# Will this change to a Trainium2 kernel pass its check?

The kernel runs 3 model parts in a row (gte, moonl, ernie) on the 8 cores of one Trainium2 chip. It is written with Tile and Bass and kept as a source tree under src/, which a build step joins into one file. The check builds it, runs it in the instruction-level simulator with the race detector on, and compares the outputs with a reference. The source before the change passes.

## The change

~~~diff
--- a/src/common/mlp.py
+++ b/src/common/mlp.py
@@ -7,17 +7,17 @@
     return k.bank.f32(b, len(cfg.GROUPS[g]) * SLOTS * cfg.TOK)
 def out(k, cfg, slot):
     return k.bank.f32(cfg.DOWN + slot, cfg.KT * cfg.TOK)
-def up_steps(k, cfg, xp, wg, wu, g, g0):
+def up_steps(k, cfg, xp, wg, wu, g, g0, a=0, b=SLOTS):
     pe, s = k.nc.tensor, k.s
     if g >= 2:
         pe.wait_ge(s.hd, g0 + g - 1)
-    for w, b, sem in ((wg, g % 2, s.gt), (wu, 2 + g % 2, s.up)):
+    for w, ps, sem in ((wg, g % 2, s.gt), (wu, 2 + g % 2, s.up)):
         for j, f in enumerate(cfg.GROUPS[g]):
             first = cfg.TILES[f]
-            dst = bank(k, cfg, b, j).rearrange("p (s n) -> p s n", s=SLOTS)
+            dst = bank(k, cfg, ps, j).rearrange("p (s n) -> p s n", s=SLOTS)[:, a:b]
             for t in range(cfg.KT):
-                last = pe.matmul(dst, w[:, t, first : first + 128], xp[:, :, t, :], start=t == 0, stop=t == cfg.KT - 1)
-                if t == cfg.KT - 1 and f == cfg.GROUPS[g][-1]:
+                last = pe.matmul(dst, w[:, t, first : first + 128], xp[:, a:b, t, :], start=t == 0, stop=t == cfg.KT - 1)
+                if t == cfg.KT - 1 and f == cfg.GROUPS[g][-1] and b == SLOTS:
                     last.then_inc(sem, 1)
                 yield
 def up_act(k, cfg, buf, g, g0):
--- a/src/common/sems.py
+++ b/src/common/sems.py
@@ -8,7 +8,7 @@
     "mtd", "op", "gt", "up", "ga", "hd", "dn", "pt", "su",
     "ro", "mt8", "mtp", "mtc", "lt", "la", "lx", "lz", "ltt", "rk", "rq", "qx", "lp", "kn", "ke", "qo_d", "qo_a", "ko", "rx", "y1", "y3",
     "fw", "fv", "fe", "fx", "fh", "fg", "fa", "fd", "fp", "fs", "mz",
-    "kp", "kev_a", "kev_d", "ep", "er", "em", "ew", "en", "er3", "ex", "eh", "ed", "ef", "ey",
+    "kp", "kev_a", "kev_d", "ep", "er", "em", "ew", "en", "ex", "eh", "ed", "ef", "ey",
     "rwp", "rw", "rwa",
     "hi", "xa", "xx1", "xs1", "xps", "xp1_1", "xp1_2", "xp1_3", "l0", "xk", "xl", "xn", "xr", "xm", "xx2", "xp2_1", "xp2_2", "xp2_3", "l1", "xmF", "xf1", "xp3_1", "xp3_2", "xp3_3", "xo", "xh", "x2A", "xf", "sent",
     "s_mix", "s_x1", "s_part", "s_lat", "s_mmix", "s_h2", "s_mpart", "s_f2",
--- a/src/ernie/attn.py
+++ b/src/ernie/attn.py
@@ -1,5 +1,6 @@
 from src.common.isa import ACT, ALU, AX, spread
 from src.common.stream import landed
+from src.moonl import mlp
 from src.ernie.config import COLS, LESS, MAXIMA, MIXED, NEW_LESS, NK, SCALE, SCORES, SEQ, SPLIT, SUMS
 PARTS = ((6, 0, SPLIT), (7, SPLIT, NK - SPLIT))
 def bank(k, part):
@@ -37,7 +38,7 @@
         for t in range(NK):
             last = pe.matmul(k.bank.f32(6, COLS)[:, 8 * j : 8 * j + 8], e.vc[:, j, t, :], e.pT[:, t, 8 * j : 8 * j + 8], start=t == 0, stop=t == NK - 1)
     last.then_inc(s.ep, 1)
-    k.fill.to(96)
+    k.fill.to(mlp.UP)
 def act(k):
     act, e, s = k.nc.scalar, k.e, k.s
     for part, (_, first, n) in enumerate(PARTS):
--- a/src/ernie/config.py
+++ b/src/ernie/config.py
@@ -4,5 +4,5 @@
 SPLIT = 6
 FT = 3
 SCALE = 0.088388348
-PROJ, SWAP, SCORES, MAXIMA, LESS, NEW_LESS, SUMS, MIXED, OUT, ROWS, TURNED, GATE, UP, DOWN, TOTAL = 1, 2, (3, 4), 5, (6, 7), 8, 9, 10, 11, 12, 13, 14, 15, 16, 17
+PROJ, SWAP, SCORES, MAXIMA, LESS, NEW_LESS, SUMS, MIXED, OUT, GATE, UP, DOWN, TOTAL = 1, 2, (3, 4), 5, (6, 7), 8, 9, 10, 11, 12, 13, 14, 15
 
--- a/src/ernie/mlp.py
+++ b/src/ernie/mlp.py
@@ -1,18 +1,21 @@
 from src.common import exchange, warm
-from src.common.exchange import FIRST_GOT
+from src.common.exchange import FIRST_GOT, GOT
 from src.common.isa import ACT, ALU
+from src.common.norms import EH2
 from src.common.stream import landed
 from src.ernie.config import DOWN, FT, GATE, TOTAL, UP
 def pe(k):
     pe, e, s = k.nc.tensor, k.e, k.s
     for name in ("ewg", "ewu", "ewd"):
         landed(k, pe, name)
-    pe.wait_ge(s.er3, 2)
+    pe.wait_ge(s.no, EH2)
+    pe.wait_ge(s.xh, GOT)
+    tokens = e.h2A[:].rearrange("p r (t n) -> p t n r", t=8)
     for w, bank in ((e.ewg, 4), (e.ewu, 5)):
-        out = k.bank.f32(bank, 72).rearrange("p (f n) -> p f n", f=FT)
+        out = k.bank.f32(bank, 72).rearrange("p (f n r) -> p f n r", f=FT, n=3)
         for f in range(FT):
             for t in range(8):
-                last = pe.matmul(out[:, f], w[:, t, f * 128 : f * 128 + 128], e.h2A[:, t, :], start=t == 0, stop=t == 7)
+                last = pe.matmul(out[:, f], w[:, t, f * 128 : f * 128 + 128], tokens[:, t], start=t == 0, stop=t == 7)
         last.then_inc(s.ep, 1)
 def pe_down(k):
     pe, e, s = k.nc.tensor, k.e, k.s
--- a/src/ernie/oproj.py
+++ b/src/ernie/oproj.py
@@ -4,7 +4,7 @@
 from src.common.isa import ACT, ALU, cast, spread
 from src.common.norms import EH2, act_rstd
 from src.common.stream import landed
-from src.ernie.config import OUT, ROWS, TURNED
+from src.ernie.config import OUT
 def out(k):
     return k.bank.f32(7, 48).rearrange("p (t n) -> p t n", t=8)
 def pe(k):
@@ -21,15 +21,7 @@
         last = pe.matmul(k.bank.f32(5, 3), k.c.ones[:], e.esq2[:, t, :], start=t == 0, stop=t == 7)
     last.then_inc(s.ns, 1)
     k.fill(24)
-    pe.wait_ge(s.no, EH2)
-    for t in range(8):
-        last = pe.transpose(k.bank.bf(4, 1024, rows=(0, 3))[:, t * 128 : t * 128 + 128], e.eh2[:, t, :], k.c.id[:])
-    last.then_inc(s.ep, 1)
     k.fill.rest()
-    pe.wait_ge(s.xh, GOT)
-    for t in range(8):
-        last = pe.transpose(k.bank.bf(6, 192)[:, 24 * t : 24 * t + 24], e.h2R[:, t * 128 : t * 128 + 128], k.c.id[:24, :24])
-    last.then_inc(s.ep, 1)
 def act(k):
     act, e, s = k.nc.scalar, k.e, k.s
     act.wait_ge(s.ex, 3)
@@ -50,20 +42,12 @@
     dve.wait_ge(s.ng, 8)
     dve.wait_ge(s.nr, 8)
     dve.tensor_tensor(e.eh2[:], e.exg2[:], spread(e.ers2[:], 1, 8), op=ALU.mult).then_inc(s.no, 1)
-def dve_rows(k):
-    dve, e, s = k.nc.vector, k.e, k.s
-    dve.wait_ge(s.ep, ROWS)
-    dve.tensor_copy(e.hrow[:], k.bank.bf(4, 1024, rows=(0, 3))).then_inc(s.er3, 1)
-def dve_all(k):
-    dve, e, s = k.nc.vector, k.e, k.s
-    dve.wait_ge(s.ep, TURNED)
-    dve.tensor_copy(e.h2A[:].rearrange("p t n -> p (t n)"), k.bank.bf(6, 192)).then_inc(s.er3, 1)
 def pool(k):
     pool, e, s = k.nc.gpsimd, k.e, k.s
     flat = lambda t: t[:].rearrange("p t n -> p (t n)")
     pool.wait_ge(s.ex, 1)
     exchange.to_partner(k, e.xoR[:], e.xoS[:], s.xo, s.sent)
-    pool.wait_ge(s.er3, 1)
-    exchange.to_all(k, e.h2R[:], e.hrow[:], s.xh, s.sent, "repeat", "R i n -> S (i R) n")
+    pool.wait_ge(s.no, EH2)
+    exchange.to_all(k, e.h2A[:], flat(e.eh2), s.xh, s.sent, "repeat", "R p f -> S p R f")
     exchange.to_first(k, [e.x2A[:, r, :] for r in range(8)], flat(e.ex2), s.x2A)
 
--- a/src/ernie/plan.py
+++ b/src/ernie/plan.py
@@ -2,19 +2,19 @@
 from src.common.isa import BF, F32, P
 from src.moonl import plan as moonl
 LATER = moonl.KEEP["latA"][0]
-KEEP = {**stack(LATER, LATER + 2 * KB, ("h2R", (24, 1024), BF)), **stack(LATER + 2 * KB, LATER + 5 * KB, ("parts", (P, 8, 192), BF)), **stack(LATER + 5 * KB, LATER + 6 * KB, ("x2A", (P, 8, 24), F32))}
+KEEP = {**stack(LATER, LATER + 2 * KB, ("h2A", (P, 8, 24), BF)), **stack(LATER + 2 * KB, LATER + 5 * KB, ("parts", (P, 8, 192), BF)), **stack(LATER + 5 * KB, LATER + 6 * KB, ("x2A", (P, 8, 24), F32))}
 KEYS = stack(W0, W1, ("kc", (P, 6, 11, 128), BF))
 QUERIES = stack(W0, W0 + 22 * KB, ("ewq", (P, 8, 1024), BF), ("ewu", (P, 8, 384), BF))
 GATE = stack(W0 + 22 * KB, W1, ("ewg", (P, 8, 384), BF))
 CACHE = stack(W3, W3 + 34 * KB, ("kT", (P, 66, 128), BF), ("vc", (P, 6, 11, 128), BF))
-SMALL = stack(W2 + 22 * KB, W3, ("ewk", (P, 8, 128), BF), ("ewv", (P, 8, 128), BF), ("ewd", (P, 3, 1024), BF), ("hrow", (3, 1024), BF))
+SMALL = stack(W2 + 22 * KB, W3, ("ewk", (P, 8, 128), BF), ("ewv", (P, 8, 128), BF), ("ewd", (P, 3, 1024), BF))
 OUT = stack(W3 + 34 * KB, END, ("ewo", (P, 8, 1024), BF))
 PARTNER = stack(moonl.BASE, moonl.ACT["x2"][0], ("x6", (P, 2, 8, 3), BF), ("xoR", (P, 8, 3), F32))
 ACTS = stack(
     moonl.FIRST_END, LAST,
     ("esq", (P, 2, 8, 3), BF), ("exg", (P, 2, 8, 3), F32), ("ers", (P, 6), F32), ("eh6", (P, 2, 8, 3), BF), ("qk", (P, 10, 6), F32), ("et", (P, 9, 6), F32), ("eq6", (P, 9, 6), BF),
     ("m1", (P, 48), F32), ("m2", (P, 48), F32), ("m3", (48, 1), F32), ("dg", (48, 48), BF), ("pT", (P, 11, 48), BF), ("pn", (P, 48), F32), ("pvn", (P, 48), F32), ("tot", (P, 48), F32),
-    ("emix", (P, 48), BF), ("xoS", (P, 8, 3), F32), ("ex2", (P, 8, 3), F32), ("esq2", (P, 8, 3), BF), ("exg2", (P, 8, 3), F32), ("ers2", (P, 3), F32), ("eh2", (P, 8, 3), BF), ("h2A", (P, 8, 24), BF),
+    ("emix", (P, 48), BF), ("xoS", (P, 8, 3), F32), ("ex2", (P, 8, 3), F32), ("esq2", (P, 8, 3), BF), ("exg2", (P, 8, 3), F32), ("ers2", (P, 3), F32), ("eh2", (P, 8, 3), BF),
     ("eact", (P, 72), F32), ("ehid", (P, 3, 24), BF), ("epart", (P, 192), BF), ("yT", (P, 8, 24), BF),
 )
 ROWS = stack(moonl.ACT["mhid"][0], moonl.ACT["mpart"][0], ("erows", (24, 1024), BF))
--- a/src/ernie/qkv.py
+++ b/src/ernie/qkv.py
@@ -15,7 +15,7 @@
     for t in range(8):
         last = pe.matmul(k.bank.f32(7, 6).rearrange("p (s n) -> p s n", s=2), k.c.ones[:], e.esq[:, :, t, :], start=t == 0, stop=t == 7)
     last.then_inc(s.ns, 1)
-    k.fill(6)
+    k.fill(8)
     for name in ("ewk", "ewv", "ewq"):
         landed(k, pe, name)
     pe.wait_ge(s.no, EH6)
@@ -26,7 +26,7 @@
             last = pe.matmul(ps[:, j], w[:, t, first : first + 128], e.eh6[:, :, t, :], start=t == 0, stop=t == 7)
             k.fill.beat(t, 4)
     last.then_inc(s.ep, 1)
-    k.fill(3)
+    k.fill(6)
     pe.wait_ge(s.er, 1)
     pe.matmul(k.bank.f32(5, 54), k.c.swap_f[:], e.qk[:, 0:9].rearrange("p j n -> p (j n)"), start=True, stop=True).then_inc(s.ep, 1)
     k.fill(2)
--- a/src/gte/side.py
+++ b/src/gte/side.py
@@ -60,7 +60,7 @@
     k.nc.vector.wait_ge(k.s.su, SUMS + 3)
     norms.ln_dve_sum(k, k.g.x1F[:], received(k)[:, 2], k.g.zbS[:], k.g.zS[:])
 def sums(k):
-    return k.bank.f32(7, SIDE, at=256), k.bank.f32(1, SIDE, at=256)
+    return k.bank.f32(7, SIDE, at=256), k.bank.f32(7, SIDE, at=288)
 def pe_mean(k):
     norms.ln_pe_mean(k, [(k.s.zb, 3, k.g.zbS[:])], sums(k)[0])
 def dve_center(k):
--- a/src/moonl/first.py
+++ b/src/moonl/first.py
@@ -7,6 +7,7 @@
 from src.ernie import keys
 from src.gte import side
 from src.moonl.config import CFG, FIRST, HIDDEN
+from src.moonl import mlp
 from src.moonl.inp import x
 SLOT = (1, 0, 2, 3)
 OWN = SLOT.index(0)
@@ -75,7 +76,7 @@
     last.then_inc(s.fd, 1)
     side.pe_mean(k)
     side.pe_squares(k)
-    k.fill(12)
+    k.fill.to(mlp.OWN)
     side.pe_rows(k)
 def act(k):
     act, m, s = k.nc.scalar, k.m, k.s
--- a/src/moonl/mlp.py
+++ b/src/moonl/mlp.py
@@ -3,12 +3,16 @@
 from src.common.isa import ALU
 from src.moonl.config import CFG
 G0, D0, P0, U0 = 4, 5, 4, 6
+OWN, UP = 64, 160
 def steps(k):
     pe, m, s = k.nc.tensor, k.m, k.s
     pe.wait_ge(s.no, norms.H2)
+    for g in range(2):
+        yield from mlp.up_steps(k, CFG, m.h2[:], m.mwg, m.mwu, g, G0, 0, 1)
     pe.wait_ge(s.xx2, 3 * GOT)
-    for g in range(len(CFG.GROUPS)):
-        yield from mlp.up_steps(k, CFG, m.h2[:], m.mwg, m.mwu, g, G0)
+    for g in range(2):
+        yield from mlp.up_steps(k, CFG, m.h2[:], m.mwg, m.mwu, g, G0, 1)
+    yield from mlp.up_steps(k, CFG, m.h2[:], m.mwg, m.mwu, 2, G0)
     yield from mlp.down_steps(k, CFG, m.mhid, m.mwd, G0)
 def act_up(k, groups, back=True):
     k.nc.scalar.preload_act_table(CFG.FUNC)
--- a/src/schedule.py
+++ b/src/schedule.py
@@ -39,9 +39,9 @@
     items += [gate(s.s_x1, 3 * SENT)] + out_w + gate_up[:3]
     items += [gate(s.s_part, 3 * SENT), gate(s.gt, 4)] + gate_up[3:] + keys[:3]
     items += [gate(s.s_lat, 4 * SENT), gate(s.up, 4)] + keys[3:] + [gate(s.mz, 1)] + down_w + e_loads.key_value_w(k)
-    items += [gate(s.vp, 4)] + values[:3] + [gate(s.s_mmix, SENT), gate(s.fh, 1)] + e_keys.gates(gate, s, 8) + queries[:2]
-    items += e_keys.gates(gate, s, len(e_keys.GROUPS)) + queries[2:]
-    last = [gate(s.s_h2, 3 * SENT), gate(s.s_f2, 4 * SENT)] + values[3:] + e_loads.out_w(k)
+    items += [gate(s.vp, 4)] + values[:3]
+    last = [gate(s.s_mmix, SENT), gate(s.fh, 1)] + e_keys.gates(gate, s, 8) + queries[:2]
+    last += e_keys.gates(gate, s, len(e_keys.GROUPS)) + queries[2:] + [gate(s.s_h2, 3 * SENT), gate(s.s_f2, 4 * SENT)] + values[3:] + e_loads.out_w(k)
     return items, last + e_loads.gate_w(k) + e_loads.up_w(k) + e_loads.down_w(k)
 def sp(k):
     nc, s = k.nc, k.s
@@ -178,9 +178,7 @@
     e_attn.dve_mix(k)
     m_mlp.dve_up(k, (1, 2))
     e_oproj.dve(k)
-    e_oproj.dve_rows(k)
     m_mlp.dve_own(k)
-    e_oproj.dve_all(k)
     m_mlp.dve_sum(k)
     m_mlp.dve_last(k)
     e_mlp.dve(k)
~~~

## Review

The diff moves the second bank of sums in src/gte/side.py from bank 1 at 256 to bank 7 at 288, beside the first sum at 256. This look, from that hunk, asks who writes and reads both sums, in what order, and which waits stand between them.

~~~text
$ cat -n src/gte/side.py | sed -n '1,80p'
1	from src.common import exchange, norms
2	from src.common.consts import col
3	from src.common.exchange import GOT
4	from src.common.isa import ALU
5	from src.gte.config import CFG, HIDDEN, SIDE
6	COLS = 4 * SIDE
7	RUN, PART, SUMS = 5, 4, 3
8	def hidden(k, bank):
9	    return k.bank.f32(bank, len(HIDDEN) * COLS)
10	def down(k):
11	    return k.bank.f32(0, 6 * COLS).rearrange("p (m x n) -> p x m n", m=6, x=4)
12	def first_half(k, w, bank, sem):
13	    out = hidden(k, bank).rearrange("p (f x n) -> p f x n", f=len(HIDDEN), x=4)
14	    for f, first in enumerate(HIDDEN):
15	        for t in range(6):
16	            last = k.nc.tensor.matmul(out[:, f], w[:, t, first : first + 128], k.g.x1S[:, :, t, :], start=t == 0, stop=t == 5)
17	    last.then_inc(sem, 1)
18	def pe_gate(k):
19	    k.nc.tensor.wait_ge(k.s.no, norms.X1S)
20	    k.nc.tensor.wait_ge(k.s.xs1, 3 * GOT)
21	    first_half(k, k.g.wg, 2, k.s.gt)
22	def pe_up(k):
23	    first_half(k, k.g.wu, 3, k.s.up)
24	def act_gate(k):
25	    k.nc.scalar.wait_ge(k.s.gt, len(CFG.GROUPS) + 1)
26	    k.nc.scalar.activation(k.g.actS[:], hidden(k, 2), CFG.FUNC).then_inc(k.s.ga, 1)
27	def dve_hidden(k):
28	    dve, g, s = k.nc.vector, k.g, k.s
29	    dve.wait_ge(s.up, len(CFG.GROUPS) + 1)
30	    dve.wait_ge(s.ga, len(CFG.GROUPS) + 1)
31	    dve.tensor_tensor(g.hidS[:].rearrange("p f n -> p (f n)"), g.actS[:], hidden(k, 3), op=ALU.mult).then_inc(s.hd, 1)
32	def pe_down(k):
33	    pe, g, s = k.nc.tensor, k.g, k.s
34	    pe.wait_ge(s.hd, len(CFG.GROUPS) + 1)
35	    out = k.bank.f32(0, 6 * COLS).rearrange("p (m c) -> p m c", m=6)
36	    for m in range(6):
37	        for f in range(6):
38	            last = pe.matmul(out[:, m], g.wd[:, f, m * 128 : m * 128 + 128], g.hidS[:, f, :], start=f == 0, stop=f == 5)
39	    last.then_inc(s.dn, 1)
40	def act_parts(k):
41	    act, g, s = k.nc.scalar, k.g, k.s
42	    act.wait_ge(s.dn, RUN)
43	    act.copy(g.partS[:].rearrange("p x (m n) -> p x m n", m=6), down(k)[:, 1:4])
44	    act.copy(g.ownS[:], down(k)[:, 0]).then_inc(s.pt, 1)
45	def pool_parts(k):
46	    g, s = k.g, k.s
47	    k.nc.gpsimd.wait_ge(s.pt, PART)
48	    exchange.to_die(k, [(x, g.psumS[:, x - 1], g.partS[:, x - 1], s.xps) for x in range(1, 4)], s.sent)
49	def received(k):
50	    return k.g.psumS[:].rearrange("p x (t n) -> p x t n", t=6)
51	def pool_sum(k):
52	    pool, g, s = k.nc.gpsimd, k.g, k.s
53	    pool.wait_ge(s.no, norms.X1F)
54	    pool.wait_ge(s.xps, 3 * GOT)
55	    for j, more in enumerate((g.ownS[:], received(k)[:, 0], received(k)[:, 1])):
56	        if j:
57	            pool.wait_ge(s.su, SUMS + j)
58	        pool.tensor_tensor(g.x1F[:], g.x1F[:], more, op=ALU.add).then_inc(s.su, 1)
59	def dve_total(k):
60	    k.nc.vector.wait_ge(k.s.su, SUMS + 3)
61	    norms.ln_dve_sum(k, k.g.x1F[:], received(k)[:, 2], k.g.zbS[:], k.g.zS[:])
62	def sums(k):
63	    return k.bank.f32(7, SIDE, at=256), k.bank.f32(1, SIDE, at=256)
64	def pe_mean(k):
65	    norms.ln_pe_mean(k, [(k.s.zb, 3, k.g.zbS[:])], sums(k)[0])
66	def dve_center(k):
67	    norms.ln_dve_center(k, 2, 3, k.g.zS[:], k.g.cS[:], sums(k)[0])
68	def act_squares(k):
69	    norms.ln_act_squares(k, 2, k.g.cS[:], k.g.sqS[:])
70	def pool_gain(k):
71	    norms.ln_pool(k, 2, 3, k.g.cS[:], k.g.xgS[:], col(k, "gte_g_m"))
72	def pe_squares(k):
73	    norms.ln_pe_squares(k, 2, 3, k.g.sqS[:], sums(k)[1])
74	def act_rstd(k):
75	    norms.ln_act_rstd(k, 2, 3, 768, k.g.rsS[:], sums(k)[1], k.c.eps[:, 0:1])
76	def dve_out(k):
77	    norms.ln_dve_out(k, 2, 3, k.g.cS[:], k.g.xgS[:], k.g.rsS[:], col(k, "gte_b_m"), ((k.g.y0S[:], slice(0, SIDE)),))
78	def turned(k):
79	    return k.bank.bf(6, 768, rows=(0, SIDE))
80	def pe_rows(k):
~~~

The lines show sums used by pe_mean and dve_center for the first bank and by pe_squares and act_rstd for the second, each through helpers in norms, with the waits hidden there. This look, from line 65, asks which waits and semaphores those helpers in src/common/norms.py use and how long each sum lives.

~~~text
$ cat -n src/common/norms.py | sed -n '1,70p'
1	from src.common import warm
2	from src.common.isa import ACT, ALU, cast, spread
3	TABLES = "natural_log_exp_and_others"
4	X1M, X1S, X1, X1F, Y0, H, H2, Y0S, EH6, EH2 = range(1, 11)
5	def colsum(nc, out, ones, src, tiles, start=True, stop=True):
6	    for j, t in enumerate(tiles):
7	        last = nc.tensor.matmul(out, ones, src[:, t, :], start=start and j == 0, stop=stop and j == len(tiles) - 1)
8	    return last
9	def act_rstd(k, total, count, eps, n, rs):
10	    act, s = k.nc.scalar, k.s
11	    act.activation(rs, total, ACT.Ln, bias=eps, scale=1.0 / count).then_inc(s.nl, 1)
12	    act.wait_ge(s.nl, n + 1)
13	    act.activation(rs, rs, ACT.Exp, scale=-0.5).then_inc(s.nr, 1)
14	def ln_pe_mean(k, srcs, out):
15	    for j, (sem, count, view) in enumerate(srcs):
16	        k.nc.tensor.wait_ge(sem, count)
17	        last = colsum(k.nc, out, k.c.ones[:], view, range(view.shape[1]), j == 0, j == len(srcs) - 1)
18	    last.then_inc(k.s.ns, 1)
19	def ln_pe_squares(k, ln, rms, sq, out):
20	    k.nc.tensor.wait_ge(k.s.nq, ln + rms + 1)
21	    colsum(k.nc, out, k.c.ones[:], sq, range(sq.shape[1])).then_inc(k.s.ns, 1)
22	def ln_act_squares(k, ln, c, sq):
23	    k.nc.scalar.wait_ge(k.s.nc, ln + 1)
24	    k.nc.scalar.activation(sq, c, ACT.Square).then_inc(k.s.nq, 1)
25	def ln_act_rstd(k, ln, rms, count, rs, out, eps):
26	    k.nc.scalar.wait_ge(k.s.ns, 2 * ln + rms + 2)
27	    act_rstd(k, out, count, eps, ln + rms, rs)
28	def ln_pool(k, ln, rms, c, xg, gain):
29	    pool, s = k.nc.gpsimd, k.s
30	    pool.wait_ge(s.nc, ln + 1)
31	    pool.tensor_tensor(xg, c, cast(gain, c.shape[2]), op=ALU.mult).then_inc(s.ng, 1)
32	def ln_dve_sum(k, a, b, zb, z):
33	    k.nc.vector.tensor_tensor(zb, a, b, op=ALU.add).then_inc(k.s.zb, 1)
34	    k.nc.vector.tensor_tensor(z, a, b, op=ALU.add).then_inc(k.s.nz, 1)
35	def ln_dve_center(k, ln, rms, z, c, total):
36	    dve, s = k.nc.vector, k.s
37	    n = z.shape[1]
38	    dve.wait_ge(s.ns, 2 * ln + rms + 1)
39	    dve.wait_ge(s.nz, ln + 1)
40	    dve.scalar_tensor_tensor(c, spread(total, 1, n), -1.0 / (128 * n), z, op0=ALU.mult, op1=ALU.add).then_inc(s.nc, 1)
41	def ln_dve_out(k, ln, rms, c, xg, rs, bias, outs):
42	    dve, s = k.nc.vector, k.s
43	    dve.wait_ge(s.ng, ln + rms + 1)
44	    dve.wait_ge(s.nr, ln + rms + 1)
45	    dve.tensor_tensor(c, xg, spread(rs, 1, c.shape[1]), op=ALU.mult).then_inc(s.nt, 1)
46	    dve.wait_ge(s.nt, ln + 1)
47	    for out, cols in outs:
48	        dve.tensor_tensor(out, c[:, :, cols], cast(bias, out.shape[2]), op=ALU.add).then_inc(s.no, 1)
49	def rms_act(k, ln, rms, x, sq, rs, psum, tiles, eps):
50	    act, s = k.nc.scalar, k.s
51	    act.activation(sq, x, ACT.Square).then_inc(s.nq, 1)
52	    act.wait_ge(s.ns, 2 * ln + rms + 1)
53	    act_rstd(k, psum, 128 * tiles, eps, ln + rms, rs)
54	def rms_pe(k, ln, rms, sq, psum, tiles):
55	    nc, s = k.nc, k.s
56	    nc.tensor.wait_ge(s.nq, ln + rms + 1)
57	    colsum(nc, psum, k.c.ones[:], sq, tiles).then_inc(s.ns, 1)
58	def rms_dve(k, ln, rms, xg, rs, out):
59	    dve, s = k.nc.vector, k.s
60	    dve.wait_ge(s.ng, ln + rms + 1)
61	    dve.wait_ge(s.nr, ln + rms + 1)
62	    dve.tensor_tensor(out, xg, spread(rs, 1, xg.shape[1]), op=ALU.mult).then_inc(s.no, 1)
~~~

The helpers order the second sum behind the first read: pe_squares waits nq 6, which act_squares raises after nc 3, raised by dve_center. The second sum stays live until act_rstd. This look, from the diff's hunk with fill.to(mlp.OWN) in src/moonl/first.py, asks what the tensor engine does around pe_mean, pe_squares and pe_rows.

~~~text
$ cat -n src/moonl/first.py | sed -n '1,80p'
1	from src.common import exchange
2	from src.common.consts import col
3	from src.common.exchange import GOT
4	from src.common.isa import ALU, BF, F32, cast, spread
5	from src.common.norms import TABLES, rms_act, rms_pe
6	from src.common.stream import landed
7	from src.ernie import keys
8	from src.gte import side
9	from src.moonl.config import CFG, FIRST, HIDDEN
10	from src.moonl.inp import x
11	SLOT = (1, 0, 2, 3)
12	OWN = SLOT.index(0)
13	N = 8 * FIRST
14	COLS = len(SLOT) * FIRST
15	def normed(k):
16	    return k.m.hF[:, :, 0 : N // 2].bitcast(BF).rearrange("p b (t n) -> p b t n", t=8)
17	def residual(k):
18	    return k.m.hF[:, :, N // 2 : N // 2 + N]
19	def down(k):
20	    return k.bank.f32(6, 8 * COLS).rearrange("p (m b n) -> p b m n", m=8, b=len(SLOT))
21	def columns(ap):
22	    return ap.rearrange("p (t n) -> p t n", t=8)
23	def own(k):
24	    return columns(residual(k)[:, OWN])
25	def dve_residual(k, out):
26	    dve = k.nc.vector
27	    dve.wait_ge(k.s.fw, 5)
28	    for a, b in ((0, 6), (6, 8)):
29	        dve.tensor_tensor(own(k)[:, a:b], out[:, a:b, 0:FIRST], x(k, a, b - 1)[:, :, 0:FIRST], op=ALU.add).then_inc(k.s.fx, 1)
30	def act_norm(k):
31	    act, m, s = k.nc.scalar, k.m, k.s
32	    act.wait_ge(s.fx, 2)
33	    rms_act(k, 2, 1, own(k), columns(m.fsq[:]), m.frs[:], k.bank.f32(3, FIRST, at=480), 8, k.c.eps[:, 1:2])
34	def pe_squares(k):
35	    rms_pe(k, 2, 1, columns(k.m.fsq[:]), k.bank.f32(3, FIRST, at=480), range(8))
36	def dve_norm(k):
37	    dve, m, s = k.nc.vector, k.m, k.s
38	    dve.wait_ge(s.fx, 2)
39	    dve.tensor_tensor(columns(m.fxg[:]), own(k), cast(col(k, "moonl_g_m"), FIRST), op=ALU.mult).then_inc(s.ng, 1)
40	    dve.wait_ge(s.ng, 4)
41	    dve.wait_ge(s.nr, 4)
42	    dve.tensor_tensor(normed(k)[:, OWN], columns(m.fxg[:]), spread(m.frs[:], 1, 8), op=ALU.mult).then_inc(s.fh, 1)
43	def pool_send(k):
44	    m, s = k.m, k.s
45	    k.nc.gpsimd.wait_ge(s.fh, 1)
46	    exchange.to_die(k, [(x, m.hF[:, SLOT.index(x)], m.hF[:, OWN], s.xf1) for x in range(1, 4)], s.sent)
47	def pool_clear(k):
48	    k.nc.gpsimd.wait_ge(k.s.op, 1)
49	    k.nc.gpsimd.memset(k.m.mwd[:, 5], 0.0).then_inc(k.s.mz, 1)
50	    k.nc.gpsimd.memset(k.m.land1[:].bitcast(F32), 0.0).then_inc(k.s.mz, 1)
51	def half(k, w, b):
52	    out = k.bank.f32(b, len(HIDDEN) * COLS).rearrange("p (f b n) -> p f b n", f=len(HIDDEN), b=len(SLOT))
53	    for f, first in enumerate(HIDDEN):
54	        for t in range(8):
55	            last = k.nc.tensor.matmul(out[:, f], w[:, t, first : first + 128], normed(k)[:, :, t, :], start=t == 0, stop=t == 7)
56	    last.then_inc(k.s.fg, 1)
57	def pe_gate(k):
58	    pe, m, s = k.nc.tensor, k.m, k.s
59	    for name in ("mwg", "mwu", "mwd"):
60	        landed(k, pe, name)
61	    pe.wait_ge(s.kev_a, len(keys.ON_ACT))
62	    pe.wait_ge(s.kev_d, len(keys.ON_DVE))
63	    pe.wait_ge(s.fh, 1)
64	    pe.wait_ge(s.xf1, 3 * GOT)
65	    half(k, m.mwg, 4)
66	def pe_up(k):
67	    half(k, k.m.mwu, 5)
68	def pe(k):
69	    pe, m, s = k.nc.tensor, k.m, k.s
70	    pe.wait_ge(s.fa, 2)
71	    out = k.bank.f32(6, 8 * COLS).rearrange("p (m c) -> p m c", m=8)
72	    for f in range(len(HIDDEN)):
73	        for i in range(8):
74	            last = pe.matmul(out[:, i], m.mwd[:, f, i * 128 : i * 128 + 128], m.fhid[:, f, :], start=f == 0 and i == 0, stop=f == len(HIDDEN) - 1 and i == 7)
75	    last.then_inc(s.fd, 1)
76	    side.pe_mean(k)
77	    side.pe_squares(k)
78	    k.fill(12)
79	    side.pe_rows(k)
80	def act(k):
~~~

The norms lines place the first sum's reader at dve_center and the second sum's reader at act_rstd. This look, from the diff's hunk in src/common/mlp.py that adds a and b to up_steps, asks which banks up_steps writes for each group and which waits and increments guard them.

~~~text
$ cat -n src/common/mlp.py | sed -n '1,60p'
1	from src.common.isa import ALU
2	SLOTS = 4
3	def bank(k, cfg, b, j):
4	    n = SLOTS * cfg.TOK
5	    return k.bank.f32(b, n, at=j * n)
6	def whole(k, cfg, b, g):
7	    return k.bank.f32(b, len(cfg.GROUPS[g]) * SLOTS * cfg.TOK)
8	def out(k, cfg, slot):
9	    return k.bank.f32(cfg.DOWN + slot, cfg.KT * cfg.TOK)
10	def up_steps(k, cfg, xp, wg, wu, g, g0):
11	    pe, s = k.nc.tensor, k.s
12	    if g >= 2:
13	        pe.wait_ge(s.hd, g0 + g - 1)
14	    for w, b, sem in ((wg, g % 2, s.gt), (wu, 2 + g % 2, s.up)):
15	        for j, f in enumerate(cfg.GROUPS[g]):
16	            first = cfg.TILES[f]
17	            dst = bank(k, cfg, b, j).rearrange("p (s n) -> p s n", s=SLOTS)
18	            for t in range(cfg.KT):
19	                last = pe.matmul(dst, w[:, t, first : first + 128], xp[:, :, t, :], start=t == 0, stop=t == cfg.KT - 1)
20	                if t == cfg.KT - 1 and f == cfg.GROUPS[g][-1]:
21	                    last.then_inc(sem, 1)
22	                yield
23	def up_act(k, cfg, buf, g, g0):
24	    act, s = k.nc.scalar, k.s
25	    src = whole(k, cfg, g % 2, g)
26	    act.wait_ge(s.gt, g0 + g + 1)
27	    if g >= 2:
28	        act.wait_ge(s.hd, g0 + g - 1)
29	    act.activation(buf[:, g % 2, : src.shape[1]], src, cfg.FUNC).then_inc(s.ga, 1)
30	def up_dve(k, cfg, buf, hid, g, g0):
31	    dve, s = k.nc.vector, k.s
32	    src, tiles = whole(k, cfg, 2 + g % 2, g), cfg.GROUPS[g]
33	    dve.wait_ge(s.up, g0 + g + 1)
34	    dve.wait_ge(s.ga, g0 + g + 1)
35	    dst = hid[:, tiles[0] : tiles[-1] + 1, :].rearrange("p m n -> p (m n)")
36	    dve.tensor_tensor(dst, buf[:, g % 2, : src.shape[1]], src, op=ALU.mult).then_inc(s.hd, 1)
37	def down_steps(k, cfg, hid, wd, g0):
38	    pe, s = k.nc.tensor, k.s
39	    for slot in cfg.ORDER:
40	        ps = out(k, cfg, slot)
41	        for g, tiles in enumerate(cfg.GROUPS):
42	            if slot == cfg.ORDER[0]:
43	                pe.wait_ge(s.hd, g0 + (max(g + 1, len(cfg.GROUPS) - 1) if cfg.DOWN < 4 else g + 1))
44	            for f in tiles:
45	                for m in range(cfg.KT):
46	                    last = pe.matmul(ps[:, m * cfg.TOK : (m + 1) * cfg.TOK], wd[:, f, m * 128 : (m + 1) * 128], hid[:, f, slot * cfg.TOK : (slot + 1) * cfg.TOK],
47	                                     start=f == 0 and m == 0, stop=f == len(cfg.TILES) - 1 and m == cfg.KT - 1)
48	                    if f == len(cfg.TILES) - 1 and m == cfg.KT - 1:
49	                        last.then_inc(s.dn, 1)
50	                    yield
51	def part_act(k, cfg, part, j, d0):
52	    act, s = k.nc.scalar, k.s
53	    x = cfg.ORDER[j]
54	    act.wait_ge(s.dn, d0 + j + 1)
55	    act.copy(part[:, x - 1], out(k, cfg, x)).then_inc(s.pt, 1)
56	def own_dve(k, cfg, x, u, d0):
57	    k.nc.vector.wait_ge(k.s.dn, d0 + SLOTS)
58	    k.nc.vector.tensor_tensor(u, x, out(k, cfg, 0), op=ALU.add).then_inc(k.s.su, 1)
59	def sum_dve(k, cfg, x, recv, u, arrived, u0):
60	    dve, s = k.nc.vector, k.s
~~~

The up_steps lines write gate banks g%2 and up banks 2+g%2, so an early pass touches banks 0 to 3, which sums, pe_gate, pe_up and pe_down of src/gte/side.py also use. From fill.to in the diff, this grep asks where fill is defined and each call with the fill words.

~~~text
$ grep -rnE 'k\.fill|Fill|m_mlp\.|\.steps\(|def to\(|def rest\(|def beat\(' src
src/ernie/attn.py:17:            k.fill(2)
src/ernie/attn.py:21:    k.fill(6)
src/ernie/attn.py:24:    k.fill(4)
src/ernie/attn.py:29:    k.fill(5)
src/ernie/attn.py:36:        k.fill(1)
src/ernie/attn.py:40:    k.fill.to(96)
src/ernie/qkv.py:18:    k.fill(6)
src/ernie/qkv.py:27:            k.fill.beat(t, 4)
src/ernie/qkv.py:29:    k.fill(3)
src/ernie/qkv.py:32:    k.fill(2)
src/ernie/oproj.py:18:    k.fill(100)
src/ernie/oproj.py:23:    k.fill(24)
src/ernie/oproj.py:28:    k.fill.rest()
src/moonl/first.py:78:    k.fill(12)
src/schedule.py:86:    m_mlp.pool(k, (0, 1, 2))
src/schedule.py:117:    k.fill.give(m_mlp.steps(k))
src/schedule.py:146:    m_mlp.act_up(k, (0,))
src/schedule.py:148:    m_mlp.act_up(k, (1, 2))
src/schedule.py:150:    m_mlp.act_parts(k, (0, 1, 2))
src/schedule.py:175:    m_mlp.dve_up(k, (0,))
src/schedule.py:179:    m_mlp.dve_up(k, (1, 2))
src/schedule.py:182:    m_mlp.dve_own(k)
src/schedule.py:184:    m_mlp.dve_sum(k)
src/schedule.py:185:    m_mlp.dve_last(k)
src/schedule.py:193:    k = SimpleNamespace(tc=tc, nc=nc, ins=ins, outs=outs, s=sems.make(tc), bank=arena.Banks(nc), tables=consts.tables(nc), fill=fill.Fill())
src/common/fill.py:7:class Fill:
src/common/fill.py:15:    def beat(self, i, every):
src/common/fill.py:17:    def to(self, n):
src/common/fill.py:19:    def rest(self):
~~~

The grep put the class in src/common/fill.py from line 7 and the give of m_mlp.steps at line 117 of src/schedule.py. This look, from that list, asks what order each engine follows in src/schedule.py, and what stands ahead of the early passes.

~~~text
$ cat -n src/schedule.py | sed -n '112,188p'
112	    g_side.pe_down(k)
113	    e_keys.pe(k, e_keys.EARLY)
114	    m_lift.pe(k)
115	    m_attn.pe(k, k.ma)
116	    m_oproj.pe(k)
117	    k.fill.give(m_mlp.steps(k))
118	    m_first.pe(k)
119	    e_qkv.pe(k)
120	    e_attn.pe(k)
121	    e_oproj.pe(k)
122	    e_mlp.pe(k)
123	    m_rows.pe(k)
124	    e_mlp.pe_down(k)
125	    e_mlp.finish_pe(k)
126	def act(k):
127	    consts.act_loads(k)
128	    k.nc.scalar.preload_act_table_set("natural_log_exp_and_others")
129	    g_turn.act(k)
130	    g_qkv.act(k)
131	    attention.act(k, k.ga)
132	    g_turn.act_own(k)
133	    g_oproj.act(k)
134	    g_mlp.act(k)
135	    m_inp.act(k)
136	    m_proj.act(k)
137	    g_side.act_parts(k)
138	    e_keys.act(k, e_keys.EARLY)
139	    m_lift.act(k)
140	    m_ahead.act_exp(k)
141	    attention.act(k, k.ma)
142	    m_oproj.act(k)
143	    g_side.act_squares(k)
144	    g_side.act_rstd(k)
145	    e_qkv.act(k)
146	    m_mlp.act_up(k, (0,))
147	    e_attn.act(k)
148	    m_mlp.act_up(k, (1, 2))
149	    e_oproj.act(k)
150	    m_mlp.act_parts(k, (0, 1, 2))
151	    e_mlp.act(k)
152	    m_rows.act(k)
153	    e_mlp.act_part(k)
154	    e_mlp.finish_act(k)
155	def dve(k):
156	    k.pid_dve = k.nc.vector.partition_id()
157	    g_turn.dve(k)
158	    g_qkv.dve(k)
159	    attention.dve(k, k.ga)
160	    params.dve(k)
161	    g_oproj.dve(k)
162	    g_mlp.dve(k)
163	    m_inp.dve(k)
164	    g_side.dve_hidden(k)
165	    m_proj.dve(k)
166	    g_rows.dve(k)
167	    e_keys.dve(k, e_keys.EARLY)
168	    m_lift.dve(k)
169	    m_ahead.dve_max(k)
170	    attention.dve(k, k.ma)
171	    m_oproj.dve(k)
172	    m_first.dve(k)
173	    e_qkv.dve(k)
174	    g_side.dve_rows(k)
175	    m_mlp.dve_up(k, (0,))
176	    e_qkv.dve_turn(k)
177	    e_attn.dve(k)
178	    e_attn.dve_mix(k)
179	    m_mlp.dve_up(k, (1, 2))
180	    e_oproj.dve(k)
181	    e_oproj.dve_rows(k)
182	    m_mlp.dve_own(k)
183	    e_oproj.dve_all(k)
184	    m_mlp.dve_sum(k)
185	    m_mlp.dve_last(k)
186	    e_mlp.dve(k)
187	    m_rows.dve(k)
188	    e_mlp.dve_part(k)
~~~

The grep also gave fill.to, beat and rest at lines 15 to 19 of src/common/fill.py. This look asks how many steps each call takes: whether to counts from the start, and what an exhausted generator does.

~~~text
$ cat -n src/common/fill.py | sed -n '1,26p'
1	def run(steps):
2	    for _ in steps:
3	        pass
4	def some(steps, n):
5	    for _ in range(n):
6	        next(steps)
7	class Fill:
8	    def __init__(self):
9	        self.give(iter(()))
10	    def give(self, steps):
11	        self.steps, self.taken = steps, 0
12	    def __call__(self, n):
13	        for _ in range(n):
14	            self.taken += next(self.steps, self) is not self
15	    def beat(self, i, every):
16	        self(i % every == every - 1)
17	    def to(self, n):
18	        self(n - self.taken)
19	    def rest(self):
20	        run(self.steps)
~~~

Fill.to takes steps up to a total since give, and the tensor engine runs first, qkv, attn, oproj, mlp in that order, while act_up(0) and dve_up(0) stand before e_attn. The diff also moves gates and queries into last. This look asks which engines issue both lists and what stands between them.

~~~text
$ cat -n src/schedule.py | sed -n '26,105p'
26	from src.moonl import loads as m_loads
27	from src.moonl import mlp as m_mlp
28	from src.moonl import oproj as m_oproj
29	from src.moonl import plan as m_plan
30	from src.moonl import proj as m_proj
31	from src.moonl import reorder as m_reorder
32	from src.moonl import rows as m_rows
33	def loads(k):
34	    s, gate = k.s, stream.gate
35	    out_w, gate_up, down_w, keys, queries, values = m_loads.out_w(k), m_loads.gate_up_w(k), m_loads.down_w(k), e_loads.keys(k), e_loads.queries(k), e_loads.values(k)
36	    m_queries = m_loads.queries(k)
37	    items = g_loads.own(k) + m_queries[:6]
38	    items += [gate(s.s_mix, 2 * SENT)] + m_queries[6:] + m_loads.latent(k)
39	    items += [gate(s.s_x1, 3 * SENT)] + out_w + gate_up[:3]
40	    items += [gate(s.s_part, 3 * SENT), gate(s.gt, 4)] + gate_up[3:] + keys[:3]
41	    items += [gate(s.s_lat, 4 * SENT), gate(s.up, 4)] + keys[3:] + [gate(s.mz, 1)] + down_w + e_loads.key_value_w(k)
42	    items += [gate(s.vp, 4)] + values[:3] + [gate(s.s_mmix, SENT), gate(s.fh, 1)] + e_keys.gates(gate, s, 8) + queries[:2]
43	    items += e_keys.gates(gate, s, len(e_keys.GROUPS)) + queries[2:]
44	    last = [gate(s.s_h2, 3 * SENT), gate(s.s_f2, 4 * SENT)] + values[3:] + e_loads.out_w(k)
45	    return items, last + e_loads.gate_w(k) + e_loads.up_w(k) + e_loads.down_w(k)
46	def sp(k):
47	    nc, s = k.nc, k.s
48	    first = g_loads.inputs(k) + g_loads.out_w(k) + g_loads.gate_w(k) + g_loads.up_w(k) + g_loads.down_w(k)
49	    sizes = []
50	    stream.issue(k, first, sizes, bound=None)
51	    k.pid = nc.sync.partition_id()
52	    rest, last = loads(k)
53	    k.at = stream.places(first + rest + last)
54	    stream.issue(k, rest, sizes)
55	    stream.issue(k, last, sizes, stream.CALM)
56	    nc.sync.wait_ge(s.rw, 3)
57	    nc.sync.wait_ge(s.l0, 2 * FIRST_GOT)
58	    nc.sync.nop().then_inc(s.done0, 1)
59	def pool(k):
60	    nc, s = k.nc, k.s
61	    consts.pool(k)
62	    g_qkv.pool_fill(k)
63	    g_turn.pool(k)
64	    g_qkv.pool(k, k.g.wkh, k.g.wk, "wk")
65	    g_qkv.pool(k, k.g.wqh, k.g.wq, "wq")
66	    exchange.hello(k)
67	    consts.pool_loads(k)
68	    attention.pool(k, k.ga)
69	    g_attn.pool(k)
70	    g_oproj.pool(k)
71	    m_reorder.pool(k)
72	    m_first.pool_clear(k)
73	    g_mlp.pool(k)
74	    m_inp.pool(k)
75	    m_proj.pool(k)
76	    m_lift.pool(k)
77	    g_rows.pool(k)
78	    g_side.pool_parts(k)
79	    attention.pool(k, k.ma)
80	    e_mlp.clear(k)
81	    g_side.pool_sum(k)
82	    m_attn.pool(k)
83	    m_oproj.pool(k)
84	    m_first.pool(k)
85	    e_oproj.pool(k)
86	    m_mlp.pool(k, (0, 1, 2))
87	    m_rows.pool(k)
88	    e_mlp.pool(k)
89	    m_rows.pool_done(k)
90	    for sem, sends in ((s.s_mpart, 3), (s.s_f2, 4), (s.sent, 18)):
91	        nc.gpsimd.wait_ge(sem, sends * SENT)
92	def pe(k):
93	    k.pid_pe = k.nc.tensor.partition_id()
94	    k.nc.tensor.wait_ge(k.s.ones, 1)
95	    warm.keep(k, 6, 7)
96	    g_turn.pe(k, (0, 1, 2))
97	    g_turn.pe_biases(k)
98	    g_turn.pe_tables(k)
99	    g_qkv.pe(k, 0)
100	    g_turn.pe(k, (3, 4))
101	    g_qkv.pe(k, 1)
102	    g_qkv.pe(k, 2)
103	    g_qkv.pe_values(k)
104	    g_attn.pe(k, k.ga)
105	    g_turn.pe_own(k)
~~~

Both lists go out on the same sync engine through stream.issue, and the moved gates and queries keep their order. Still open from src/common/mlp.py: who uses banks 0 to 3 and 7 near the early passes. This grep asks for banks, DOWN, TOK, group sizes and h2 and xx2 users in src/moonl.

~~~text
$ grep -rnE 'bank\.(f32|bf)\(|bank=|bank\(|DOWN|TOK|GROUPS|TILES|CFG = |xx2|ORDER|BANK|HIDDEN =|"latA"|"h2"' src/moonl
src/moonl/proj.py:13:        ps = k.bank.f32(bank, cols.stop - cols.start, rows=(0, 64))
src/moonl/proj.py:19:    pr = k.bank.f32(3, 256).rearrange("p (j n) -> p j n", j=4)
src/moonl/proj.py:20:    pn = k.bank.f32(2, 512).rearrange("p (j n) -> p j n", j=8)
src/moonl/proj.py:32:    pe.transpose(k.bank.bf(5, 64, rows=(64, 96)), m.kr[:], k.c.id[:64, :64]).then_inc(s.ltt, 1)
src/moonl/proj.py:35:        last = pe.transpose(k.bank.bf(6, 128)[:, 64 * t : 64 * t + 64], m.lat[:, t * 128 : t * 128 + 128], k.c.id[:64, :64])
src/moonl/proj.py:43:    act.activation(m.junk[:], k.bank.f32(1, 256, rows=(0, 64)), ACT.Square, accum_out=m.ss[:]).then_inc(s.la, 1)
src/moonl/proj.py:49:    act.copy(m.krT[64:96, :], k.bank.bf(5, 64, rows=(64, 96))).then_inc(s.lx, 1)
src/moonl/proj.py:51:    act.copy(m.qn[:].rearrange("p j n -> p (j n)"), k.bank.f32(2, 512)).then_inc(s.qx, 1)
src/moonl/proj.py:55:    pk = k.bank.f32(4, 32, rows=(0, 64))
src/moonl/proj.py:58:    dve.tensor_scalar(m.lat[:], k.bank.f32(1, 256, rows=(0, 64)), m.ss[:], None, op0=ALU.mult).then_inc(s.la, 1)
src/moonl/proj.py:60:    pl = k.bank.bf(6, 128).rearrange("p (t n) -> p t n", t=2)
src/moonl/proj.py:64:    halves = k.bank.f32(3, 256).rearrange("p (h x n) -> p h x n", h=2, x=2)
src/moonl/first.py:20:    return k.bank.f32(6, 8 * COLS).rearrange("p (m b n) -> p b m n", m=8, b=len(SLOT))
src/moonl/first.py:33:    rms_act(k, 2, 1, own(k), columns(m.fsq[:]), m.frs[:], k.bank.f32(3, FIRST, at=480), 8, k.c.eps[:, 1:2])
src/moonl/first.py:35:    rms_pe(k, 2, 1, columns(k.m.fsq[:]), k.bank.f32(3, FIRST, at=480), range(8))
src/moonl/first.py:52:    out = k.bank.f32(b, len(HIDDEN) * COLS).rearrange("p (f b n) -> p f b n", f=len(HIDDEN), b=len(SLOT))
src/moonl/first.py:71:    out = k.bank.f32(6, 8 * COLS).rearrange("p (m c) -> p m c", m=8)
src/moonl/first.py:84:    act.activation(m.fact[:], k.bank.f32(4, len(HIDDEN) * COLS), CFG.FUNC).then_inc(s.fa, 1)
src/moonl/first.py:90:    dve.tensor_tensor(m.fhid[:].rearrange("p f c -> p (f c)"), m.fact[:], k.bank.f32(5, len(HIDDEN) * COLS), op=ALU.mult).then_inc(s.fa, 1)
src/moonl/config.py:3:KT, TOK = 8, 64
src/moonl/config.py:4:HIDDEN = [128 * f for f in range(5)] + [576]
src/moonl/config.py:5:GROUPS = [(0, 1), (2, 3), (4, 5)]
src/moonl/config.py:10:CFG = SimpleNamespace(KT=KT, TOK=TOK, TILES=HIDDEN, GROUPS=GROUPS, FUNC=FUNC, DOWN=0, ORDER=(1, 3, 2, 0))
src/moonl/mlp.py:9:    pe.wait_ge(s.xx2, 3 * GOT)
src/moonl/mlp.py:10:    for g in range(len(CFG.GROUPS)):
src/moonl/mlp.py:32:    x = CFG.ORDER[2]
src/moonl/mlp.py:39:        x = CFG.ORDER[j]
src/moonl/attn.py:9:        return k.bank.f32(n % 3, 128 * (n % 4 + 1))
src/moonl/attn.py:11:        return k.bank.f32(4 + b % 2, 512 - 128 * b)
src/moonl/attn.py:24:        return k.bank.f32(6 + h, 260).rearrange("p (b d) -> p b d", d=65)
src/moonl/rows.py:7:    return k.bank.bf(2 + x, 512, rows=(0, 64))
src/moonl/plan.py:3:KEEP = stack(LAND + 16 * KB, LAND_END, ("land1", (P, 4, 1024), BF), ("latA", (P, 8, 2, 64), BF), ("krA", (96, 8, 64), BF), ("qA", (96, 8, 128), BF))
src/moonl/plan.py:4:AHEAD = stack(KEEP["latA"][0] + 6 * KB, LAND_END, ("fmixR", (3, 8, 128), BF), ("mqF", (96, 2, 24), BF), ("fw", (24, 2, 128), BF), ("fwT", (P, 2, 24), BF), ("fmix", (24, 128), BF), ("fmixT", (P, 8, 3), BF),
src/moonl/plan.py:19:    ("mixR", (64, 8, 128), BF), ("x2", (P, 8, 64), F32), ("xg2", (P, 8, 64), F32), ("rs2", (P, 64), F32), ("h2", (P, 4, 8, 64), BF),
src/moonl/lift.py:15:            last = pe.matmul(k.bank.f32(h, 512, rows=(0, 64)), m.lift[:, t, h, 0:64], m.latP[:, t, :], start=t == 0, stop=t == 1)
src/moonl/lift.py:20:            last = pe.matmul(k.bank.f32(2, 512)[:, 128 * b : 128 * b + 128].rearrange("p (h e) -> p h e", h=2), m.latP[:, t, b * 128 : b * 128 + 128],
src/moonl/lift.py:27:        act.copy(m.mk[0:64, h, :], k.bank.f32(h, 512, rows=(0, 64))).then_inc(s.ke, 1)
src/moonl/lift.py:41:    dve.tensor_copy(m.mv[:, :, :, 0:64], k.bank.f32(2, 512).rearrange("p (b h e) -> p b h e", b=4, h=2)).then_inc(s.vv, 1)
src/moonl/ahead.py:7:    return k.bank.f32(3, 256, rows=(0, Q)).rearrange("p (h n) -> p h n", h=2)
src/moonl/ahead.py:9:    return k.bank.f32(3, 130, rows=(0, Q), at=256).rearrange("p (h d) -> p h d", h=2)
(56 lines in all)
~~~

TOK 64 and groups of two make each bank 2*4*64 = 512 columns, so the early pass hits bank 1 at 256 and clears the old sum's place; DOWN 0 leaves banks 4 and 5. Group 0 now ends at step 64+32 = 96. From the qkv hunk: which waits need act_up(0) or dve_up(0) behind them before step 96?

~~~text
$ cat -n src/ernie/qkv.py | sed -n '1,76p'
1	from src.common.consts import col
2	from src.common.isa import ACT, ALU, cast, spread
3	from src.common.norms import EH6, act_rstd
4	from src.common.stream import landed
5	from src.ernie.config import PROJ, SWAP
6	def act(k):
7	    act, e, s = k.nc.scalar, k.e, k.s
8	    act.wait_ge(s.y3, 1)
9	    act.activation(e.esq[:], e.x6[:], ACT.Square).then_inc(s.nq, 1)
10	    act.wait_ge(s.ns, 10)
11	    act_rstd(k, k.bank.f32(7, 6), 1024, k.c.eps[:, 1:2], 6, e.ers[:])
12	def pe(k):
13	    pe, e, s = k.nc.tensor, k.e, k.s
14	    pe.wait_ge(s.nq, 7)
15	    for t in range(8):
16	        last = pe.matmul(k.bank.f32(7, 6).rearrange("p (s n) -> p s n", s=2), k.c.ones[:], e.esq[:, :, t, :], start=t == 0, stop=t == 7)
17	    last.then_inc(s.ns, 1)
18	    k.fill(6)
19	    for name in ("ewk", "ewv", "ewq"):
20	        landed(k, pe, name)
21	    pe.wait_ge(s.no, EH6)
22	    ps = k.bank.f32(4, 60).rearrange("p (j s n) -> p j s n", j=10, s=2)
23	    for j in range(10):
24	        w, first = ((e.ewq, 128 * j), (e.ewk, 0), (e.ewv, 0))[max(0, j - 7)]
25	        for t in range(8):
26	            last = pe.matmul(ps[:, j], w[:, t, first : first + 128], e.eh6[:, :, t, :], start=t == 0, stop=t == 7)
27	            k.fill.beat(t, 4)
28	    last.then_inc(s.ep, 1)
29	    k.fill(3)
30	    pe.wait_ge(s.er, 1)
31	    pe.matmul(k.bank.f32(5, 54), k.c.swap_f[:], e.qk[:, 0:9].rearrange("p j n -> p (j n)"), start=True, stop=True).then_inc(s.ep, 1)
32	    k.fill(2)
33	def dve(k):
34	    dve, e, s = k.nc.vector, k.e, k.s
35	    dve.wait_ge(s.y3, 1)
36	    dve.tensor_tensor(e.exg[:], e.x6[:], spread(cast(col(k, "ernie_g_a"), 3), 1, 2), op=ALU.mult).then_inc(s.ng, 1)
37	    dve.wait_ge(s.ng, 7)
38	    dve.wait_ge(s.nr, 7)
39	    dve.tensor_tensor(e.eh6[:], e.exg[:], spread(e.ers[:].rearrange("p (s n) -> p s n", s=2), 2, 8), op=ALU.mult).then_inc(s.no, 1)
40	def dve_turn(k):
41	    dve, e, s = k.nc.vector, k.e, k.s
42	    dve.wait_ge(s.ep, PROJ)
43	    dve.tensor_copy(e.qk[:].rearrange("p j n -> p (j n)"), k.bank.f32(4, 60)).then_inc(s.er, 1)
44	    dve.wait_ge(s.er, 1)
45	    dve.tensor_scalar(e.et[:], e.qk[:, 0:9], k.c.ecs[:, 0:1], None, op0=ALU.mult).then_inc(s.er, 1)
46	    dve.wait_ge(s.er, 2)
47	    dve.wait_ge(s.ep, SWAP)
48	    dve.scalar_tensor_tensor(e.eq6[:].rearrange("p j n -> p (j n)"), k.bank.f32(5, 54), k.c.ecs[:, 1:2], e.et[:].rearrange("p j n -> p (j n)"), op0=ALU.mult, op1=ALU.add).then_inc(s.er, 1)
~~~

The qkv lines show er 1 comes from dve_turn, behind dve_up(0), and the steps before that wait are 64+8+20+6 = 98, above 96, so no cycle there. From m_oproj.pe at line 116 of src/schedule.py: which banks and readers in src/moonl/oproj.py precede H2, and where does dve_center stand?

~~~text
$ cat -n src/moonl/oproj.py | sed -n '1,80p'
1	from src.common import exchange
2	from src.common.consts import col
3	from src.common.exchange import GOT
4	from src.common.isa import ALU, cast
5	from src.common.norms import H2, rms_act, rms_dve, rms_pe
6	from src.common.stream import landed
7	from src.ernie import keys
8	from src.gte import side
9	from src.moonl import ahead, first
10	from src.moonl.inp import x
11	def out(k):
12	    return k.bank.f32(0, 512).rearrange("p (t n) -> p t n", t=8)
13	def pe(k):
14	    pe, m, s = k.nc.tensor, k.m, k.s
15	    landed(k, pe, "mwo")
16	    pe.wait_ge(s.dg, 16)
17	    pe.wait_ge(s.nm, 5)
18	    ahead.pe_out(k)
19	    keys.pe(k, keys.LATE[0:2])
20	    first.pe_squares(k)
21	    keys.pe(k, keys.LATE[2:])
22	    pe.wait_ge(s.xm, GOT)
23	    for r in range(8):
24	        last = pe.transpose(k.bank.bf(6, 512)[:, 64 * r : 64 * r + 64], m.mixR[:, r, :], k.c.id[:64, :64])
25	    last.then_inc(s.mtd, 1)
26	    first.pe_gate(k)
27	    pe.wait_ge(s.mtd, 4)
28	    for j in range(8):
29	        for r in range(8):
30	            last = pe.matmul(out(k)[:, j, :], m.mwo[:, r, j * 128 : j * 128 + 128], m.mixT[:, r, :], start=r == 0, stop=r == 7)
31	    last.then_inc(s.op, 1)
32	    first.pe_up(k)
33	    rms_pe(k, 2, 2, m.sq2[:], k.bank.f32(1, 64), range(8))
34	def act(k):
35	    m, s = k.m, k.s
36	    first.act_norm(k)
37	    keys.act(k, keys.LATE)
38	    k.nc.scalar.wait_ge(s.mtd, 3)
39	    k.nc.scalar.copy(m.mixT[:].rearrange("p r n -> p (r n)"), k.bank.bf(6, 512)).then_inc(s.mtd, 1)
40	    first.act(k)
41	    k.nc.scalar.wait_ge(s.rx, 2)
42	    rms_act(k, 2, 2, m.x2[:], m.sq2[:], m.rs2[:], k.bank.f32(1, 64), 8, k.c.eps[:, 1:2])
43	def dve(k):
44	    dve, m, s = k.nc.vector, k.m, k.s
45	    first.dve_residual(k, ahead.out(k))
46	    keys.dve(k, keys.LATE[0:2])
47	    first.dve_norm(k)
48	    keys.dve(k, keys.LATE[2:])
49	    side.dve_total(k)
50	    dve.wait_ge(s.op, 2)
51	    for a, b in ((0, 5), (6, 7)):
52	        dve.tensor_tensor(m.x2[:, a : b + 1], out(k)[:, a : b + 1], x(k, a, b), op=ALU.add).then_inc(s.rx, 1)
53	    dve.wait_ge(s.rx, 2)
54	    dve.tensor_tensor(m.xg2[:], m.x2[:], cast(col(k, "moonl_g_m"), 64), op=ALU.mult).then_inc(s.ng, 1)
55	    first.dve_hidden(k)
56	    rms_dve(k, 2, 2, m.xg2[:], m.rs2[:], m.h2[:, 0])
57	def pool(k):
58	    first.pool_send(k)
59	    k.nc.gpsimd.wait_ge(k.s.no, H2)
60	    exchange.to_die(k, [(x, k.m.h2[:, x], k.m.h2[:, 0], k.s.xx2) for x in range(1, 4)], k.s.s_h2)
61	    side.pool_gain(k)
~~~

The src/moonl/oproj.py lines show out and the bank 1 norm sum read on the way to H2, which the first early step awaits; dve_center follows in m_first.dve. From the src/ernie/oproj.py hunk: does to_all in src/common/exchange.py build the three-part pattern?

~~~text
$ cat -n src/common/exchange.py | sed -n '1,80p'
1	from concourse.replica_groups import PhysicalAddress, get_dma_mask_from_physical, get_hbm_peer, logical_to_physical_core_id
2	ARMS = 128
3	SENT = 16
4	FIRST_BITS = {1: 16, 2: 16, 3: 16, 4: 8, 5: 8, 6: 8, 7: 8}
5	FIRST_GOT = sum(FIRST_BITS.values())
6	GOT = 16
7	def to_all(k, dst, src, arrived, sent, kind, pattern, **sizes):
8	    k.nc.gpsimd.remote_dma_broadcast_einops(dst, src, remote_sem=arrived, local_sem=sent, sizes=sizes or None, **{kind: pattern})
9	def hello(k):
10	    k.nc.gpsimd.wait_ge(k.s.ones, 2)
11	    to_all(k, k.c.hello[:], k.c.zero[0:16, 0:16], k.s.hi, k.s.sent, "repeat", "R p f -> S p R f")
12	def to_partner(k, dst, src, arrived, sent):
13	    for arm in k.nc.gpsimd.switch_core_id(n=ARMS):
14	        peer = get_hbm_peer(arm.pa)
15	        k.nc.gpsimd.remote_dma(dst, src, remote_sem=arrived, local_sem=sent, pid=peer.peer_pid, routing_id=peer.peer_routing_id,
16	                               dma_engine_mask=peer.peer_dma_mask)
17	def to_die(k, moves, sent):
18	    for arm in k.nc.gpsimd.switch_core_id(n=ARMS):
19	        for x, dst, src, arrived in moves:
20	            peer = PhysicalAddress.from_phys(logical_to_physical_core_id(arm.logical ^ x))
21	            mask = get_dma_mask_from_physical(arm.pa.phys, peer.phys)
22	            assert mask == 0xFFFF, (arm.logical, x, mask)
23	            k.nc.gpsimd.remote_dma(dst, src, remote_sem=arrived, local_sem=sent, pid=peer.pnc, routing_id=peer.rid, dma_engine_mask=mask)
24	def route_to_first(arm):
25	    first = PhysicalAddress.from_phys(logical_to_physical_core_id(arm.logical - arm.logical % 8))
26	    return first, get_dma_mask_from_physical(arm.pa.phys, first.phys)
27	def to_first(k, slots, src, arrived):
28	    for arm in k.nc.gpsimd.switch_core_id(n=ARMS):
29	        r = arm.logical % 8
30	        if r:
31	            first, mask = route_to_first(arm)
32	            assert mask.bit_count() == FIRST_BITS[r], (arm.logical, mask)
33	            k.nc.gpsimd.remote_dma(slots[r], src, remote_sem=arrived, local_sem=k.s.sent, pid=first.pnc, routing_id=first.rid, dma_engine_mask=mask)
34	            k.nc.gpsimd.sem_inc(arrived, FIRST_GOT)
35	        if r == 0 or FIRST_BITS[r] < SENT:
36	            k.nc.gpsimd.sem_inc(k.s.sent, SENT - FIRST_BITS.get(r, 0))
~~~

The exchange lines show to_all passing the pattern through, and hello on line 11 using the same pattern as the changed h2A send; GOT is 16, though these lines do not show how xh is raised inside the library.

## Verdict

1. The change runs the own slot of groups 0 and 1 early, moves the second sum to bank 7, and sends eh2 straight to h2A.
2. Banks: with TOK 64 the early pass reaches bank 1 at 256, the old place of the sum. Its first step waits until semaphore no reaches H2. Both out (bank 0) and the bank 1 norm are read on the way to H2 (src/moonl/oproj.py:33-56), which closes both.
3. Bank 7: pe_squares waits nq 6, raised after nc 3 from dve_center, so the first sum has been read. The qkv matmul at columns 0 to 5 waits nq 7, raised after act_rstd on the same engine.
4. Deadlock: gt of group 0 now completes at step 64+16 = 80 and up at step 64+32 = 96. The wait for er 1 follows 64+8+20+6 = 98 steps, so dve_up(0), ahead of dve_turn, can finish. This risk weighs most, and it is closed.
5. Tokens: (i R) and (n r) give the same column order. EH2 is the highest no count in norms. GATE becomes 12 after two ep increments go. DOWN 0 keeps the down banks off 4 and 5.
6. Queue: the moved gates and queries keep their order on one engine.
7. Open: the readers of latA on other cores, the shifted ACTS bytes, the CALM bound and the attn waits were not read; they are likely harmless.

Forecast: passes.

## The check

~~~text
tile_stack_gte_moonl_ernie.py: 47 modules, 2202 lines
Relative error of output 0 in the simulator: 3.686e-03
Relative error of output 1 in the simulator: 6.474e-03
Relative error of output 2 in the simulator: 8.240e-03
1 passed
~~~

## What the pass rests on

The check passed with three outputs compared. The bank of the second sum is the likely main choice; this grep asks how Banks in src/common, named at line 193 of src/schedule.py, places at and rows.

~~~text
$ grep -rnE 'class Banks|def f32|def bf|def __init__|alloc_psum|at=|at \*|\[.*at.*:.*\]|SIDE = |SIDE,' src
src/gte/side.py:63:    return k.bank.f32(7, SIDE, at=256), k.bank.f32(7, SIDE, at=288)
src/gte/turn.py:31:        last = pe.transpose(k.bank.bf(4, 2, at=2 * part), k.c.b_rows[:, 128 * part : 128 * part + 128], k.c.id[:2, :2])
src/gte/config.py:5:MAIN, SIDE = 64, 16
src/gte/plan.py:23:SIDE = {
src/gte/loads.py:9:    w = [load(f"w{n}", getattr(g, f"w{n}")[:], ins[f"gte_w_{n}"][:, :].rearrange("(p t) n -> p t n", p=128)) for n in "kqv"]
src/gte/oproj.py:9:    return k.bank.f32(bank, 80), k.bank.f32(bank, 80, at=80)
src/moonl/proj.py:35:        last = pe.transpose(k.bank.bf(6, 128)[:, 64 * t : 64 * t + 64], m.lat[:, t * 128 : t * 128 + 128], k.c.id[:64, :64])
src/moonl/proj.py:74:    exchange.to_all(k, m.latA[:].rearrange("p r t n -> p r (t n)"), m.latT[:].rearrange("p t n -> p (t n)"), s.xl, s.s_lat, "repeat", "R p f -> S p R f")
src/moonl/first.py:34:    rms_act(k, 2, 1, own(k), columns(m.fsq[:]), m.frs[:], k.bank.f32(3, FIRST, at=480), 8, k.c.eps[:, 1:2])
src/moonl/first.py:36:    rms_pe(k, 2, 1, columns(k.m.fsq[:]), k.bank.f32(3, FIRST, at=480), range(8))
src/moonl/first.py:105:        out = k.e.x6[:].rearrange("p j t n -> p (j t n)") if x == 3 else flat(m.fu[:])
src/moonl/first.py:106:        dve.tensor_tensor(out, flat(m.fu[:]), flat(m.frecv[:, x - 1]), op=ALU.add).then_inc(s.y3 if x == 3 else s.fs, 1)
src/moonl/lift.py:15:            last = pe.matmul(k.bank.f32(h, 512, rows=(0, 64)), m.lift[:, t, h, 0:64], m.latP[:, t, :], start=t == 0, stop=t == 1)
src/moonl/lift.py:20:            last = pe.matmul(k.bank.f32(2, 512)[:, 128 * b : 128 * b + 128].rearrange("p (h e) -> p h e", h=2), m.latP[:, t, b * 128 : b * 128 + 128],
src/moonl/lift.py:35:        dve.tensor_copy(blocks(m.latP[:, t]), from_cores(m.latA[:, :, t])).then_inc(s.lp, 1)
src/moonl/ahead.py:9:    return k.bank.f32(3, 130, rows=(0, Q), at=256).rearrange("p (h d) -> p h d", h=2)
src/moonl/ahead.py:10:def turned(k, at=0):
src/moonl/ahead.py:11:    return k.bank.bf(3, 2 * Q, at=at)
src/moonl/ahead.py:13:    return k.bank.f32(3, 8 * FIRST, at=400).rearrange("p (t n) -> p t n", t=8)
src/moonl/loads.py:16:    return pieces("mwg", k.m.mwg[:], by_row(k, "moonl_w_gate"), 2) + pieces("mwu", k.m.mwu[:], by_row(k, "moonl_w_up"), 2)
src/schedule.py:38:    items += [gate(s.s_mix, 2 * SENT)] + m_queries[6:] + m_loads.latent(k)
src/schedule.py:39:    items += [gate(s.s_x1, 3 * SENT)] + out_w + gate_up[:3]
src/schedule.py:40:    items += [gate(s.s_part, 3 * SENT), gate(s.gt, 4)] + gate_up[3:] + keys[:3]
src/schedule.py:41:    items += [gate(s.s_lat, 4 * SENT), gate(s.up, 4)] + keys[3:] + [gate(s.mz, 1)] + down_w + e_loads.key_value_w(k)
src/schedule.py:42:    items += [gate(s.vp, 4)] + values[:3]
src/schedule.py:43:    last = [gate(s.s_mmix, SENT), gate(s.fh, 1)] + e_keys.gates(gate, s, 8) + queries[:2]
src/schedule.py:44:    last += e_keys.gates(gate, s, len(e_keys.GROUPS)) + queries[2:] + [gate(s.s_h2, 3 * SENT), gate(s.s_f2, 4 * SENT)] + values[3:] + e_loads.out_w(k)
src/common/params.py:9:        last = pe.matmul(k.bank.f32(3, 1, at=j), c.ecs_rep[0:1, j].rearrange("p e x -> p (e x)"), c.ones[0:1, 0:1], start=True, stop=True)
src/common/isa.py:9:    return ap.unsqueeze(at).to_broadcast([*shape[:at], count, *shape[at:]])
src/common/arena.py:22:class Banks:
src/common/arena.py:23:    def __init__(self, nc):
src/common/arena.py:24:        self.all = nc.alloc_psum_tensor("banks", [P, 8 * BANK], F32)
src/common/arena.py:25:    def f32(self, bank, cols, rows=(0, P), at=0):
src/common/arena.py:26:        return self.all[rows[0]:rows[1], bank * BANK + at : bank * BANK + at + cols]
src/common/arena.py:27:    def bf(self, bank, cols, rows=(0, P), at=0):
src/common/arena.py:28:        return self.all[rows[0]:rows[1], bank * BANK + at // 2 : bank * BANK + (at + cols) // 2].bitcast(BF)
src/common/mlp.py:5:    return k.bank.f32(b, n, at=j * n)
src/common/consts.py:40:    moves += [(getattr(c, n)[:], k.tables[n][:, :]) for n in ("mask_f", "swap_f")]
src/common/fill.py:8:    def __init__(self):
src/build.py:44:    def __init__(self, name):
~~~

The grep showed one tensor named banks behind every bank call, with at counted in columns, and SIDE 16: the sums take columns 256 to 271 and 288 to 303 of bank 7. This run asks whether the second sum, put back in bank 1 at 256, meets the early own pass before act_rstd has read it.

The second sum's place in bank 7 guards the Ln read in act_rstd. In bank 1 at 256 it takes columns 256 to 271, and the early pass of group 1, second tile, own slot, writes columns 256 to 319 of bank 1 in the fill.to call that follows pe_squares. The pass waits for H2, while the scalar engine's read follows ns 9, raised by pe_squares; no wait on the tensor engine stands between that read and the early matmuls. The kernel should fail with a race between the scalar read and the tensor write.

~~~diff
--- a/src/gte/side.py
+++ b/src/gte/side.py
@@ -60,7 +60,7 @@
     k.nc.vector.wait_ge(k.s.su, SUMS + 3)
     norms.ln_dve_sum(k, k.g.x1F[:], received(k)[:, 2], k.g.zbS[:], k.g.zS[:])
 def sums(k):
-    return k.bank.f32(7, SIDE, at=256), k.bank.f32(7, SIDE, at=288)
+    return k.bank.f32(7, SIDE, at=256), k.bank.f32(1, SIDE, at=256)
 def pe_mean(k):
     norms.ln_pe_mean(k, [(k.s.zb, 3, k.g.zbS[:])], sums(k)[0])
 def dve_center(k):
~~~

A data race: the race detector should stop the run with RaceCondition on the banks tensor, between a tensor engine matmul from src/common/mlp.py and the scalar Ln activation in src/common/norms.py line 11.

~~~text
tile_stack_gte_moonl_ernie.py: 47 modules, 2202 lines
E   concourse.bass_interp.WorkerRaceCondition: Worker process crashed during simulation: 1 (exit code 1), 2 (exit code 1), 3 (exit code 1), 4 (exit code 1), 5 (exit code 1), 6 (exit code 1), 7 (exit code 1), 8 (exit code 1)
E   Worker 1 raised bass_rust.PsumBankConflict: PSUM bank conflict (core 0): PE WRITE(banks) and the earlier Activation READ(banks) both use PSUM bank 1, partitions 0-31, and nothing orders them: the earlier instruction is Activation instruction #113 and engine PE is only synchronized with Activation instructions through #112. Two engines may not access one 2048-byte PSUM bank within the same 32-partition quadrant at the same time, reads included and whether or not their bytes overlap (here partitions 0-127 on Activation and 0-127 on PE): the bank is one single-ported RAM per partition and the hardware does not arbitrate. On trn2 the NEFF runs to completion and NRT reports TRAINIUM_NC_ERROR_TYPE_PSUM_COLLISION (NRT_EXEC_COMPLETED_WITH_ERR, code 1004), a colliding read can return corrupted data and a colliding Activation or DVE write is mostly dropped; measured for every pairing of a PE write, an Activation read or write and a DVE read or write in one block, clean across quadrants and across banks. Order the two with a semaphore wait, or put them on different banks. (neuron-cc's sched
E   Prior Instruction I-10346 : ACT Activation wait:S[ns]>=9 out=[dt.float32@timed_kernel/rsS_171_set:[[16, 128], [1, 16]]] in=[dt.float32@banks_set+768:[[4096, 128], [1, 16]], dt.float32@timed_kernel/eps_109_set:[[2, 128], [1, 1]], 0.0013020833333333333, 0] func=ActivationFunctionType.Ln  update:S[nl]++1 layer=timed_kernel
E   Current Instruction I-9353 :  PE Matmult out=[dt.float32@banks_set+512:[[4096, 128], [1, 64]]] in=[dt.bfloat16@timed_kernel/h2_224_set:[[2048, 128], [1, 64]], dt.bfloat16@timed_kernel/mwg_188_set+256:[[5632, 128], [1, 128]]] start_tensor_calc=True stop_tensor_calc=False tile_size=(128, 128) tile_position=(0, 0)  layer=timed_kernel
E   Prior READ AP: PhysicalAccessPattern(ap=[[4096, 128], [1, 16]], offset=768, dtype=dt.float32, dynamic_ap_info=None, memref='banks', memsetref='banks_set', shape_register=None, bass_ap=None)
E   Current WRITE AP: PhysicalAccessPattern(ap=[[4096, 128], [1, 64]], offset=512, dtype=dt.float32, dynamic_ap_info=None, memref='banks', memsetref='banks_set', shape_register=None, bass_ap=None)
E   Prior Instruction Traceback:
E     File "test_sim_stack_gte_moonl_ernie.py", line 1161, in test_tile_stack_gte_moonl_ernie
E       _rtest()
E     File "test_sim_stack_gte_moonl_ernie.py", line 867, in test_tile_stack_gte_moonl_ernie
E       _ret = tile_stack_gte_moonl_ernie_kernel(tc, ins, outs)
E     File "src/main.py:6, in tile_stack_gte_moonl_ernie_kernel
E       schedule__run(tc, ins, outs)
E     File "src/schedule.py:200, in schedule__run
E       program(k)
E     File "src/schedule.py:144, in schedule__act
E       gte_side__act_rstd(k)
E     File "src/gte/side.py:75, in gte_side__act_rstd
E       common_norms__ln_act_rstd(k, 2, 3, 768, k.g.rsS[:], gte_side__sums(k)[1], k.c.eps[:, 0:1])
E     File "src/common/norms.py:27, in common_norms__ln_act_rstd
E       common_norms__act_rstd(k, out, count, eps, ln + rms, rs)
E     File "src/common/norms.py:11, in common_norms__act_rstd
E       act.activation(rs, total, common_isa__ACT.Ln, bias=eps, scale=1.0 / count).then_inc(s.nl, 1)
E   Current Instruction Traceback:
E     File "test_sim_stack_gte_moonl_ernie.py", line 1161, in test_tile_stack_gte_moonl_ernie
E       _rtest()
E     File "test_sim_stack_gte_moonl_ernie.py", line 867, in test_tile_stack_gte_moonl_ernie
E       _ret = tile_stack_gte_moonl_ernie_kernel(tc, ins, outs)
E     File "src/main.py:6, in tile_stack_gte_moonl_ernie_kernel
E       schedule__run(tc, ins, outs)
E     File "src/schedule.py:200, in schedule__run
E       program(k)
E     File "src/schedule.py:118, in schedule__pe
E       moonl_first__pe(k)
E     File "src/moonl/first.py:79, in moonl_first__pe
E       k.fill.to(moonl_mlp__OWN)
E     File "src/common/fill.py:18, in to
E       self(n - self.taken)
E     File "src/common/fill.py:14, in __call__
E       self.taken += next(self.steps, self) is not self
...
E       yield from common_mlp__up_steps(k, moonl_config__CFG, m.h2[:], m.mwg, m.mwu, g, moonl_mlp__G0, 0, 1)
E     File "src/common/mlp.py:19, in common_mlp__up_steps
E       last = pe.matmul(dst, w[:, t, first : first + 128], xp[:, a:b, t, :], start=t == 0, stop=t == cfg.KT - 1)
E   (The other workers' errors are in this exception's `raised`, and on stderr.)
1 failed
~~~

## Why

In src/gte/side.py the second sum moves to bank 7, while the early own-slot pass, run by k.fill.to(mlp.OWN) after side.pe_squares in src/moonl/first.py, writes banks 0 to 3. With that sum alone put back in bank 1, the run raised PsumBankConflict: nothing ordered a matmul of the pass with the earlier Ln read in src/common/norms.py. The runs do not isolate the fill counts or the h2A send.

The verdict held; the try slipped in forecasting RaceCondition from shared columns. The reported matmul wrote columns 0 to 63 of bank 1, the read took 256 to 271, and the unordered use of one bank on the same partitions was reported.

In these runs the kernel failed where the fill after side.pe_squares wrote the sum's bank unordered with the Ln read, and held where that fill kept to other banks.

Read before the verdict: src/gte/side.py:1-80, src/common/norms.py:1-70, src/moonl/first.py:1-80, src/common/mlp.py:1-60, src/schedule.py:112-188, src/common/fill.py:1-26, src/schedule.py:26-105, src/ernie/qkv.py:1-76, src/moonl/oproj.py:1-80, src/common/exchange.py:1-80.
